# Will this change to a Trainium2 kernel pass its check?

The kernel runs 3 model parts in a row (pe, gru, lumina) on the 8 cores of one Trainium2 chip. It is written with Tile and Bass and kept as a source tree under src/, which a build step joins into one file. The check builds it, runs it in the instruction-level simulator with the race detector on, and compares the outputs with a reference. The source before the change passes.

## The change

~~~diff
--- a/src/common/rope.py
+++ b/src/common/rope.py
@@ -1,23 +1,27 @@
 from src.common.names import ALU, P
 class Tables:
-    def __init__(self, wide, banks):
-        self.wide, self.banks, self.turned, self.copied = wide, banks, {}, {}
-    def add(self, k, angles, out):
-        nc, sb, g = k.nc, k.sb, len(self.copied)
-        n, slot = angles.shape[1], 4 * (g % 2)
-        k.pool.after(k.pe, self.turned.get(g - 2))
-        for h in range(2):
-            src = angles.unsqueeze(3).broadcast_to([P, n, 32, 2])
-            spread = k.pool.mark(nc.gpsimd.tensor_copy(self.wide[:, slot : slot + n, h], src))
-        ps = sb.bank_bf(self.banks[g % 2])
+    def __init__(self, wide, bank):
+        self.wide, self.bank, self.turned, self.copied = wide, bank, 0, 0
+    def add(self, k, jobs):
+        nc, sb = k.nc, k.sb
+        k.pool.after(k.pe, self.turned)
+        for i, (angles, _) in enumerate(jobs):
+            n = angles.shape[1]
+            for h in range(2):
+                src = angles.unsqueeze(3).broadcast_to([P, n, 32, 2])
+                spread = k.pool.mark(nc.gpsimd.tensor_copy(self.wide[:, 4 * i : 4 * i + n, h], src))
         k.pe.after(k.pool, spread)
-        k.pe.after(k.act, self.copied.get(g - 2))
-        for t in range(n):
-            src = self.wide[:, slot + t].rearrange("p h i two -> p (h i two)")
-            inst = nc.tensor.transpose(ps[:, t * P : (t + 1) * P], src, sb.k_ident[:, :])
-        self.turned[g] = k.pe.mark(inst)
-        k.act.after(k.pe, self.turned[g])
-        self.copied[g] = k.act.mark(nc.scalar.copy(out, ps[:, 0 : n * P].rearrange("p (t c b) -> p t c b", c=8, b=16)))
+        k.pe.after(k.act, self.copied)
+        ps = sb.bank_bf(self.bank)
+        for i, (angles, _) in enumerate(jobs):
+            for t in range(angles.shape[1]):
+                src = self.wide[:, 4 * i + t].rearrange("p h i two -> p (h i two)")
+                inst = nc.tensor.transpose(ps[:, (4 * i + t) * P : (4 * i + t + 1) * P], src, sb.k_ident[:, :])
+        self.turned = k.pe.mark(inst)
+        k.act.after(k.pe, self.turned)
+        for i, (angles, out) in enumerate(jobs):
+            cols = ps[:, 4 * i * P : (4 * i + angles.shape[1]) * P]
+            self.copied = k.act.mark(nc.scalar.copy(out, cols.rearrange("p (t c b) -> p t c b", c=8, b=16)))
 class Turn:
     cos = sin = done = turned = None
 def rotate(k, raw, raw_mark, n, cos, sin, bank, bank_free, t1, t2, before, outs, adder):
--- a/src/lumina/enter.py
+++ b/src/lumina/enter.py
@@ -3,7 +3,7 @@
 from src.common.names import ALU, P
 from src.lumina import load, mod
 from src.lumina.config import EPS, KC, SHIFT_A, XC
-BANK_X, BANK_N, BANKS_ANGLES = 5, 6, (4, 7)
+BANK_X, BANK_N, BANK_ANGLES = 5, 6, 7
 def turn(k, rows, mark, bank, out, copier):
     ps = k.sb.bank_bf(bank)[:, 0 : XC * 32]
     k.pe.after(*mark)
@@ -43,10 +43,9 @@
     for line, mark in free:
         k.pe.after(line, mark)
     batch.done(k.pool)
-    tables = rope.Tables(sb.l_angx, BANKS_ANGLES)
-    for i, out in enumerate((sb.l_cosT, sb.l_sinT)):
-        tables.add(k, sb.l_angn[:, i], out[:, :].rearrange("p (c s b) -> p s c b", s=2, b=16))
-    return tables.copied[1]
+    angles = rope.Tables(sb.l_angx, BANK_ANGLES)
+    angles.add(k, [(sb.l_angn[:, i], out[:, :].rearrange("p (c s b) -> p s c b", s=2, b=16)) for i, out in enumerate((sb.l_cosT, sb.l_sinT))])
+    return angles.copied
 def blank(k):
     nc, sb = k.nc, k.sb
     nc.vector.memset(sb.l_qa[64:128, :, :], 0.0)
--- a/src/pe/first.py
+++ b/src/pe/first.py
@@ -3,6 +3,7 @@
 from src.pe.config import CHUNKS, TILES, columns
 LAST = {3: 0, 7: 1, 9: 2}
 ROTATE = {8: 0, 10: 1, 12: 2}
+ANGLES = {6: 0, 9: 1, 11: 2}
 IDLE = {1: 3, 2: 3, 3: 3, 7: 2, 9: 2}
 def blank(k):
     nc, sb = k.nc, k.sb
@@ -15,8 +16,7 @@
     p.blank = blank(k)
     tables.use(k, tables.GATES)
     loads.consts.done(k.pe)
-    jobs = [(sb.pe_angn[:, i, c[0] : c[0] + c[1]], columns(out, c)) for c in CHUNKS for i, out in enumerate((sb.pe_cosT, sb.pe_sinT))]
-    angles = rope.Tables(sb.pe_angx, (4, 5))
+    angles = rope.Tables(sb.pe_angx, project.BANK_SPARE)
     norm.stats(k, n, 0, loads.x[0])
     norm.rows(k, n, 0)
     norm.stats(k, n, 1, loads.x[1])
@@ -30,17 +30,18 @@
             norm.rows(k, n, t)
         if t - 1 < TILES:
             norm.scale(k, n, t - 1)
+            k.pe.after(k.act, angles.copied)
             norm.turn(k, n, t - 1, (0, 1), project.BANK_SPARE, IDLE.get(t - 1, 0))
         if t == 3:
             scaled, bias = project.fold(k, loads.qkv, loads.early)
-        if 5 <= t < 8:
+        i = ANGLES.get(t)
+        if i is not None:
             loads.angles.done(k.pool)
-            angles.add(k, *jobs[2 * t - 10])
-            angles.add(k, *jobs[2 * t - 9])
+            c = CHUNKS[i]
+            angles.add(k, [(sb.pe_angn[:, a, c[0] : c[0] + c[1]], columns(out, c)) for a, out in enumerate((sb.pe_cosT, sb.pe_sinT))])
         i = ROTATE.get(t)
         if i is not None:
-            k.pe.after(k.act, angles.copied[5])
-            project.turn(k, p, i, CHUNKS[i], angles.copied[5], k.dve if i == 2 else k.pool)
+            project.turn(k, p, i, CHUNKS[i], angles.copied, k.dve if i == 2 else k.pool)
             project.values(k, p, i, CHUNKS[i], marks[i][2], bias)
         i = LAST.get(t - 1)
         if i is not None:
~~~

## Review

The change merges the rope angle transposes into one bank per phase and moves the PE-phase calls. This first look asks how src/pe/first.py orders statistics, turns, angle tables and rotations before the change.

~~~text
$ cat -n src/pe/first.py | sed -n '1,70p'
1	from src.common import rope, tables
2	from src.pe import norm, project
3	from src.pe.config import CHUNKS, TILES, columns
4	LAST = {3: 0, 7: 1, 9: 2}
5	ROTATE = {8: 0, 10: 1, 12: 2}
6	IDLE = {1: 3, 2: 3, 3: 3, 7: 2, 9: 2}
7	def blank(k):
8	    nc, sb = k.nc, k.sb
9	    k.pool.chain(nc.gpsimd.memset(sb.pe_va[:, :, 64:192], 1.0))
10	    k.pool.chain(nc.gpsimd.memset(sb.pe_qa[64:128, :, :], 0.0))
11	    return k.pool.chain(nc.gpsimd.memset(sb.pe_ka[64:128, :, :], 1.0))
12	def run(k, loads):
13	    sb = k.sb
14	    n, p = norm.Norm(), project.Chunks()
15	    p.blank = blank(k)
16	    tables.use(k, tables.GATES)
17	    loads.consts.done(k.pe)
18	    jobs = [(sb.pe_angn[:, i, c[0] : c[0] + c[1]], columns(out, c)) for c in CHUNKS for i, out in enumerate((sb.pe_cosT, sb.pe_sinT))]
19	    angles = rope.Tables(sb.pe_angx, (4, 5))
20	    norm.stats(k, n, 0, loads.x[0])
21	    norm.rows(k, n, 0)
22	    norm.stats(k, n, 1, loads.x[1])
23	    norm.rows(k, n, 1)
24	    norm.scale(k, n, 0)
25	    norm.turn(k, n, 0, (0, 1), project.BANK_SPARE, 10)
26	    marks = {}
27	    for t in range(2, TILES + 3):
28	        if t < TILES:
29	            norm.stats(k, n, t, loads.x[t])
30	            norm.rows(k, n, t)
31	        if t - 1 < TILES:
32	            norm.scale(k, n, t - 1)
33	            norm.turn(k, n, t - 1, (0, 1), project.BANK_SPARE, IDLE.get(t - 1, 0))
34	        if t == 3:
35	            scaled, bias = project.fold(k, loads.qkv, loads.early)
36	        if 5 <= t < 8:
37	            loads.angles.done(k.pool)
38	            angles.add(k, *jobs[2 * t - 10])
39	            angles.add(k, *jobs[2 * t - 9])
40	        i = ROTATE.get(t)
41	        if i is not None:
42	            k.pe.after(k.act, angles.copied[5])
43	            project.turn(k, p, i, CHUNKS[i], angles.copied[5], k.dve if i == 2 else k.pool)
44	            project.values(k, p, i, CHUNKS[i], marks[i][2], bias)
45	        i = LAST.get(t - 1)
46	        if i is not None:
47	            marks[i] = project.products(k, p, i, CHUNKS[i], [(k.act, n.copied[t - 1]), (k.dve, scaled)])
48	            project.raw(k, p, i, CHUNKS[i][3], marks[i])
49	    k.norms, p.last = n, marks[2][2]
50	    return p
~~~

The loop runs t from 2 to TILES+2, with angle additions at t 5 to 7 and rotations at t 8, 10, 12; the old PE wait used copied[5]. This look asks which banks src/pe/project.py uses and what waits on them, including BANK_SPARE.

~~~text
$ cat -n src/pe/project.py | sed -n '1,80p'
1	from src.common import rope
2	from src.common.names import ACT, ALU, P
3	from src.pe.config import CHUNKS, KC
4	BANK_Q, BANK_K, BANKS_TURN, BANK_V, BANK_SPARE = 2, 3, (4, 5), 6, 7
5	def fold(k, weights, early):
6	    nc, sb = k.nc, k.sb
7	    weights.done(k.pe)
8	    early.done(k.pe)
9	    ps, pv = sb.bank(BANK_Q), sb.bank(BANK_K)[:, 0:P]
10	    for i in range(2):
11	        for c in range(KC):
12	            nc.tensor.matmul(ps[:, i : i + 1], lhsT=sb.w_qkv[:, i, c], rhs=sb.v_ba[:, c : c + 1], start=(c == 0), stop=False)
13	        inst = nc.tensor.matmul(ps[:, i : i + 1], lhsT=sb.v_bqkv[:, i], rhs=sb.k_ones[0:1, 0:1], start=False, stop=True)
14	    qk = k.pe.mark(inst)
15	    for c in range(KC):
16	        nc.tensor.matmul(pv, lhsT=sb.v_ba[:, c : c + 1].broadcast_to([P, P]), rhs=sb.w_qkv[:, 2, c], start=(c == 0), stop=False)
17	    v = k.pe.mark(nc.tensor.matmul(pv, lhsT=sb.k_ones[0:1, :], rhs=sb.v_bqkv[:, 2], start=False, stop=True))
18	    early.done(k.dve)
19	    gains = k.dve.mark(nc.vector.tensor_copy(sb.v_gaf[:, :], sb.v_ga[:, :]))
20	    k.dve.after(k.pe, qk)
21	    nc.vector.tensor_copy(sb.v_cqk[:, :], ps[:, 0:2])
22	    k.act.after(k.pe, v)
23	    bias = k.act.mark(nc.scalar.copy(sb.pe_cvb[:, :], pv))
24	    k.dve.after(k.pe, v)
25	    k.dve.after(k.dve, gains)
26	    for c in range(KC):
27	        inst = nc.vector.tensor_scalar_mul(sb.w_qkv[:, :, c], sb.w_qkv[:, :, c], sb.v_gaf[:, c : c + 1])
28	    return k.dve.mark(inst), bias
29	class Chunks:
30	    def __init__(self):
31	        self.raw, self.turns, self.values = {}, {}, {}
32	def products(k, s, i, chunk, ready):
33	    nc, sb = k.nc, k.sb
34	    _, _, t0, n, _, _ = chunk
35	    for line, mark in ready:
36	        k.pe.after(line, mark)
37	    marks = []
38	    for which, bank in enumerate((BANK_Q, BANK_K)):
39	        ps = sb.bank(bank)[:, 0:n]
40	        k.pe.after(k.act, s.raw.get((i - 1, which)))
41	        for c in range(KC):
42	            inst = nc.tensor.matmul(ps, lhsT=sb.w_qkv[:, which, c], rhs=sb.pe_hT[:, c, t0 : t0 + n], start=(c == 0), stop=(c == KC - 1))
43	        marks.append(k.pe.mark(inst))
44	    ps = sb.bank(BANK_V)[:, 0:n]
45	    k.pe.after(k.dve, s.values.get(i - 1))
46	    for t in range(n // P):
47	        for c in range(KC):
48	            at = t0 + t * P
49	            inst = nc.tensor.matmul(ps[:, t * P : (t + 1) * P], lhsT=sb.pe_hT[:, c, at : at + P], rhs=sb.w_qkv[:, 2, c], start=(c == 0), stop=(c == KC - 1))
50	    marks.append(k.pe.mark(inst))
51	    return marks
52	def raw(k, s, i, n, marks):
53	    for which, bank in enumerate((BANK_Q, BANK_K)):
54	        k.act.after(k.pe, marks[which])
55	        before = s.turns.get((i - 1, which))
56	        if before:
57	            k.act.after(k.pool, before.cos)
58	        s.raw[i, which] = k.act.mark(
59	            k.nc.scalar.activation(out=k.sb.pe_qb[:, which, 0:n], in_=k.sb.bank(bank)[:, 0:n], func=ACT.Identity, bias=k.sb.v_cqk[:, which : which + 1], scale=1.0)
60	        )
61	def turn(k, s, i, chunk, tables, adder):
62	    sb = k.sb
63	    _, _, t0, n, _, _ = chunk
64	    cols = slice(t0, t0 + n)
65	    k.pool.after(k.act, tables)
66	    k.dve.after(k.act, tables)
67	    for which, dst in enumerate((sb.pe_qa, sb.pe_ka)):
68	        outs = [(slice(0, 64), dst[0:64, 0, cols]), (slice(64, 128), dst[0:64, 1, cols])]
69	        before = s.turns.get((i - 1, which))
70	        s.turns[i, which] = rope.rotate(
71	            k, sb.pe_qb[:, which, 0:n], (k.act, s.raw[i, which]), n, sb.pe_cosT[:, cols], sb.pe_sinT[:, cols], BANKS_TURN[which],
72	            (k.dve, before.sin if before else None), sb.pe_t1[:, which, 0:n], sb.pe_t2[:, which, 0:n], before, outs, adder,
73	        )
74	def values(k, s, i, chunk, mark, bias):
75	    nc, sb = k.nc, k.sb
76	    _, _, t0, n, _, _ = chunk
77	    ps = sb.bank(BANK_V)[:, 0:n].rearrange("p (t f) -> p t f", f=P)
78	    a, tiles = t0 // P, n // P
79	    k.dve.after(k.pe, mark)
80	    k.dve.after(k.act, bias)
~~~

The loop of src/pe/first.py showed norm.turn given BANK_SPARE and an idle count on nearly each pass. This look asks what norm.turn writes into BANK_SPARE, on which engine, and with which waits.

~~~text
$ cat -n src/pe/norm.py | sed -n '1,80p'
1	from src.common import consts
2	from src.common.warm import warm
3	from src.common.names import ALU, P
4	from src.pe.config import CHUNKS, EPS, KC
5	class Norm:
6	    def __init__(self):
7	        self.stats, self.roots, self.rows, self.turned, self.copied = {}, {}, {}, {}, {}
8	def stats(k, s, t, x_batch):
9	    nc, sb, slot = k.nc, k.sb, t % 3
10	    x = sb.pe_x[:, t]
11	    x_batch.done(k.dve)
12	    nc.vector.bn_stats(sb.v_st[:, slot, 0], x[:, 0:512])
13	    m = k.dve.mark(nc.vector.bn_stats(sb.v_st[:, slot, 1], x[:, 512:1024]))
14	    k.dve.after(k.dve, m)
15	    s.stats[t] = k.dve.mark(nc.vector.bn_aggr(sb.v_mv[:, slot], sb.v_st[:, slot].rearrange("p a b -> p (a b)")))
16	def rows(k, s, t):
17	    nc, sb, slot = k.nc, k.sb, t % 3
18	    rs = sb.v_rs[:, slot : slot + 1]
19	    k.pool.after(k.dve, s.stats[t])
20	    k.pool.chain(nc.gpsimd.tensor_scalar_add(rs, sb.v_mv[:, slot, 1:2], EPS))
21	    s.roots[t] = k.pool.mark(consts.inverse_root(k, rs, 1))
22	def scale(k, s, t):
23	    nc, sb, slot = k.nc, k.sb, t % 3
24	    k.dve.after(k.pool, s.roots[t])
25	    k.dve.after(k.dve, s.stats[t])
26	    k.dve.after(k.pe, s.turned.get(t - 4))
27	    s.rows[t] = k.dve.mark(
28	        nc.vector.tensor_scalar(out=sb.pe_hn[:, t % 4], in0=sb.pe_x[:, t], scalar1=sb.v_mv[:, slot, 0:1], scalar2=sb.v_rs[:, slot : slot + 1], op0=ALU.subtract, op1=ALU.mult)
29	    )
30	def turn(k, s, t, banks, spare, idle):
31	    nc, sb, bank = k.nc, k.sb, banks[t % 2]
32	    ps = sb.bank_bf(bank).rearrange("p (k t) -> p k t", k=KC)
33	    warm(k, spare, idle)
34	    k.pe.after(k.dve, s.rows[t])
35	    k.pe.after(k.act, s.copied.get(t - 2))
36	    for c in range(KC):
37	        inst = nc.tensor.transpose(ps[:, c], sb.pe_hn[:, t % 4, c:1024:KC], sb.k_ident[:, :])
38	    s.turned[t] = k.pe.mark(inst)
39	    first, blocks, at, n, _, _ = CHUNKS[min(t // 4, 2)]
40	    dst = sb.pe_hT[:, :, at : at + n].rearrange("p k (c i b) -> p k i c b", c=8, i=blocks)[:, :, t - first]
41	    k.act.after(k.pe, s.turned[t])
42	    s.copied[t] = k.act.mark(nc.scalar.copy(dst, ps.rearrange("p k (c b) -> p k c b", b=16)))
~~~

Idle matmuls go to BANK_SPARE, bank 7, before the turns whose idle count is not zero, and turn transposes go to banks 0 and 1. Hazards: angle results in bank 7 overwritten by idle matmuls or others; raw, rotate and values waits; wide reuse. This look asks what rope.rotate waits on.

~~~text
$ cat -n src/common/rope.py | sed -n '1,60p'
1	from src.common.names import ALU, P
2	class Tables:
3	    def __init__(self, wide, banks):
4	        self.wide, self.banks, self.turned, self.copied = wide, banks, {}, {}
5	    def add(self, k, angles, out):
6	        nc, sb, g = k.nc, k.sb, len(self.copied)
7	        n, slot = angles.shape[1], 4 * (g % 2)
8	        k.pool.after(k.pe, self.turned.get(g - 2))
9	        for h in range(2):
10	            src = angles.unsqueeze(3).broadcast_to([P, n, 32, 2])
11	            spread = k.pool.mark(nc.gpsimd.tensor_copy(self.wide[:, slot : slot + n, h], src))
12	        ps = sb.bank_bf(self.banks[g % 2])
13	        k.pe.after(k.pool, spread)
14	        k.pe.after(k.act, self.copied.get(g - 2))
15	        for t in range(n):
16	            src = self.wide[:, slot + t].rearrange("p h i two -> p (h i two)")
17	            inst = nc.tensor.transpose(ps[:, t * P : (t + 1) * P], src, sb.k_ident[:, :])
18	        self.turned[g] = k.pe.mark(inst)
19	        k.act.after(k.pe, self.turned[g])
20	        self.copied[g] = k.act.mark(nc.scalar.copy(out, ps[:, 0 : n * P].rearrange("p (t c b) -> p t c b", c=8, b=16)))
21	class Turn:
22	    cos = sin = done = turned = None
23	def rotate(k, raw, raw_mark, n, cos, sin, bank, bank_free, t1, t2, before, outs, adder):
24	    nc, sb, r = k.nc, k.sb, Turn()
25	    r.adder = adder
26	    ps = sb.bank(bank)[:, 0:n]
27	    for line in (k.pe, k.pool):
28	        line.after(*raw_mark)
29	    k.pe.after(*bank_free)
30	    r.turned = k.pe.mark(nc.tensor.matmul(ps, lhsT=sb.k_turn[:, :], rhs=raw, start=True, stop=True))
31	    if before:
32	        k.pool.after(before.adder, before.done)
33	        k.dve.after(before.adder, before.done)
34	    r.cos = k.pool.mark(nc.gpsimd.tensor_mul(t1, raw, cos))
35	    k.dve.after(k.pe, r.turned)
36	    r.sin = k.dve.mark(nc.vector.tensor_mul(t2, ps, sin))
37	    adder.after(k.pool, r.cos)
38	    adder.after(k.dve, r.sin)
39	    for rows, dst in outs:
40	        inst = adder.e.tensor_tensor(out=dst, in0=t1[rows], in1=t2[rows], op=ALU.add)
41	        r.done = k.pool.chain(inst) if adder is k.pool else k.dve.mark(inst)
42	    return r
~~~

The lines of norm.turn showed warm called on the spare bank without a wait of its own. This look asks where in src/ warm is defined and called, and which lines name a bank, so that other users of bank 7 appear.

~~~text
$ grep -rnE 'warm\(|BANK[A-Z_]* *=|BANK[A-Z_]*, BANK|BANKS?_[A-Z]+.* = |BANK_SPARE' src
src/pe/first.py:25:    norm.turn(k, n, 0, (0, 1), project.BANK_SPARE, 10)
src/pe/first.py:33:            norm.turn(k, n, t - 1, (0, 1), project.BANK_SPARE, IDLE.get(t - 1, 0))
src/pe/norm.py:33:    warm(k, spare, idle)
src/pe/output.py:4:BANKS = (0, 1, 2, 3)
src/pe/output.py:5:BANKS_NORM = (4, 5)
src/pe/layer.py:39:    k.cols = vectors.turn(k, loads.late, project.BANK_SPARE)
src/pe/layer.py:42:    warm(k, 5, 12)
src/pe/layer.py:51:            warm(k, 6, 8)
src/pe/mlp.py:6:BANKS = (0, 1, 2, 3, 6, 7, 4, 5)
src/pe/mlp.py:7:BANKS_ROWS = (4, 7)
src/pe/project.py:4:BANK_Q, BANK_K, BANKS_TURN, BANK_V, BANK_SPARE = 2, 3, (4, 5), 6, 7
src/pe/project.py:38:    for which, bank in enumerate((BANK_Q, BANK_K)):
src/pe/project.py:53:    for which, bank in enumerate((BANK_Q, BANK_K)):
src/pe/attention.py:5:BANKS_MAX, BANKS_SCORE, BANKS_OUT = (0, 2), (4, 5), (6, 7)
src/gru/state.py:3:BANK_A, BANK_B = 5, 6
src/gru/steps.py:5:BANKS_A, BANKS_B, BANK_SPARE = (0, 1), (2, 3), 7
src/gru/steps.py:89:            warm(k, BANK_SPARE, 9)
src/common/warm.py:1:def warm(k, bank, count):
src/common/arena.py:3:BANK = 512
src/lumina/output.py:6:BANKS, BANK_SUM, BANKS_NORM, BANK_SPARE = (0, 1, 2, 6), 7, (3, 4), 5
src/lumina/output.py:25:    warm(k, BANK_SPARE, 20)
src/lumina/output.py:39:        lambda i: warm(k, BANK_SPARE, (4, 6)[i]),
src/lumina/output.py:44:    warm(k, BANK_SPARE, 16)
src/lumina/layer.py:4:BANK_SPARE = 7
src/lumina/layer.py:24:    warm(k, BANK_SPARE, 8)
src/lumina/mlp.py:4:BANKS_GATE, BANKS_UP, BANKS_DOWN, BANK_SUM, BANK_ROWS = (0, 2), (1, 6), (3, 4, 5, 7), 0, 1
src/lumina/project.py:4:BANKS_MEAN, BANKS_V = (3, 4, 5), (6, 7)
src/lumina/mod.py:4:BANK = 7
src/lumina/enter.py:6:BANK_X, BANK_N, BANKS_ANGLES = 5, 6, (4, 7)
src/lumina/attention.py:4:BANKS_MAX, BANK_ROWS, BANKS_SCORE, BANKS_OUT = (3, 4, 5), (6, 7), (0, 1, 2), (3, 4, 5)
~~~

The grep placed BANK = 512 at line 3 of src/common/arena.py. This look asks how large a bank is in bfloat16 columns.

~~~text
$ cat -n src/common/arena.py | sed -n '1,60p'
1	from src.common.names import BF, F32, P
2	FIRST, END = 16512, 229344
3	BANK = 512
4	STAGES = ("start", "qkv", "att", "wo", "up", "down", "gru", "gru_out", "l_in", "l_qkv", "l_att", "l_wo", "l_ff", "l_down", "end")
5	WIDTH = {BF: 2, F32: 4}
6	def row_bytes(shape, dtype):
7	    n = WIDTH[dtype]
8	    for d in shape[1:]:
9	        n *= d
10	    return n
11	def clash(a, b):
12	    (_, at_a, shape_a, type_a, from_a, to_a), (_, at_b, shape_b, type_b, from_b, to_b) = a, b
13	    bytes_meet = at_a < at_b + row_bytes(shape_b, type_b) and at_b < at_a + row_bytes(shape_a, type_a)
14	    stage = STAGES.index
15	    return bytes_meet and stage(from_a) <= stage(to_b) and stage(from_b) <= stage(to_a)
16	class Arena:
17	    def __init__(self, nc, rows):
18	        self.rows = list(rows)
19	        for i, a in enumerate(self.rows):
20	            assert a[1] % 32 == 0 and FIRST + a[1] + row_bytes(a[2], a[3]) <= END, a
21	            for b in self.rows[:i]:
22	                assert not clash(a, b), (a, b)
23	        self._whole = {}
24	        for name, at, shape, dtype, _, _ in self.rows:
25	            self._whole[name] = nc.alloc_sbuf_tensor_at(name, list(shape), dtype, offset=FIRST + at)
26	            setattr(self, name, self._whole[name])
27	        self._psum = nc.alloc_psum_tensor("psum_banks", [P, 8 * BANK], F32)
28	    def whole(self, names):
29	        shapes = {name: shape for name, _, shape, _, _, _ in self.rows}
30	        return [*(self._whole[n][tuple(slice(None) for _ in shapes[n])] for n in names), self._psum[:, :]]
31	    def bank(self, first, count=1):
32	        return self._psum[:, first * BANK : (first + count) * BANK]
33	    def bank_bf(self, first, count=1):
34	        return self.bank(first, count).bitcast(BF)
~~~

The arena lines showed 512 float32 words per bank, so 1024 bfloat16 columns. src/pe/first.py imports columns from src/pe/config.py, along with CHUNKS and TILES. This look asks how many tiles each chunk has and which tokens its columns cover.

~~~text
$ cat -n src/pe/config.py | sed -n '1,40p'
1	from src.common.names import CORES, P
2	TOKENS, WIDTH, HIDDEN = 1280, 1024, 4096
3	KC = WIDTH // P
4	HEAD = 64
5	TILES = TOKENS // P
6	OWN = TOKENS // CORES
7	SLOTS = 16
8	EPS = 1e-5
9	SCALE = 0.125
10	CHUNKS = ((0, 4, 0, 512, 64, 0), (4, 4, 512, 512, 64, 64), (8, 2, 1024, 256, 32, 128))
11	def columns(ap, chunk):
12	    _, blocks, at, n, _, _ = chunk
13	    return ap[:, at : at + n].rearrange("p (c i b) -> p i c b", c=CORES, i=blocks)
~~~

The grep showed src/pe/layer.py line 39 giving BANK_SPARE to vectors.turn and warm calls at lines 42 and 51. This look asks what precedes and follows the PE phase on bank 7.

~~~text
$ cat -n src/pe/layer.py | sed -n '1,80p'
1	from src.common import consts, tables, vectors
2	from src.common.lines import Batch
3	from src.common.warm import warm
4	from src.gru import layer as gru_layer
5	from src.lumina import layer as lumina_layer
6	from src.lumina import load as lumina_load
7	from src.lumina import mod
8	from src.pe import attention, first, load, mlp, output, project
9	from src.pe.config import TILES
10	class Loads:
11	    def __init__(self, k):
12	        tc = k.tc
13	        self.early, self.late, self.consts, self.qkv = (Batch(tc, n) for n in ("early", "late", "consts", "qkv"))
14	        self.angles, self.own = Batch(tc, "angles"), Batch(tc, "own")
15	        self.x = [Batch(tc, f"x{t}") for t in range(TILES)]
16	def start(k):
17	    loads = Loads(k)
18	    load.x_tiles(k, loads.x)
19	    consts.load(k, loads.consts)
20	    load.projection_weights(k, loads.qkv)
21	    vectors.load_early(k, loads.early)
22	    load.angles(k, loads.angles)
23	    vectors.load_late(k, loads.late)
24	    return loads
25	def run(k):
26	    nc, sb = k.nc, k.sb
27	    loads = start(k)
28	    loads.x[TILES - 1].done(k.sp)
29	    for key, out, in_ in (*load.output_weights(k), *load.up_weights(k), *load.down_weights(k)[:4]):
30	        k.stream.push(key, out, in_)
31	    projected = first.run(k, loads)
32	    for which in range(2):
33	        k.sp.after(projected.turns[2, which].adder, projected.turns[2, which].done)
34	    load.own_rows(k, loads.own)
35	    for key, out, in_ in load.down_weights(k)[4:]:
36	        k.stream.push(key, out, in_, [(k.dve, k.norms.rows[TILES - 1])])
37	    for key, out, in_ in lumina_load.mod_weights(k)[:1]:
38	        k.stream.push(key, out, in_, [(k.pe, projected.last)])
39	    k.cols = vectors.turn(k, loads.late, project.BANK_SPARE)
40	    silu = mod.condition(k, (k.pool, k.cols))
41	    s = attention.run(k, projected)
42	    warm(k, 5, 12)
43	    x_mark = output.own_transposed(k, loads.own, (2, 3), (s.max_ring.read[s.max_ring.count - 1],) * 2)
44	    for key, out, in_ in lumina_load.mod_weights(k)[1:]:
45	        k.stream.push(key, out, in_, [(k.dve, x_mark)])
46	    def idle(i):
47	        if i == 0:
48	            k.pe.after(k.dve, s.divided[2, 1])
49	            k.mod = mod.columns(k, silu, 0, 9)
50	        else:
51	            warm(k, 6, 8)
52	            mod.send(k, k.mod)
53	    h2 = output.run(k, x_mark, s, idle)
54	    tables.use(k, tables.GELU)
55	    act, x2_mark = mlp.up(k, h2)
56	    tables.use(k, tables.GATES)
57	    for line in (k.act, k.dve):
58	        k.x.departed(line, k.x.sent)
59	    gru_layer.prefetch(k)
60	    lumina_layer.prefetch_early(k)
61	    entry = gru_layer.Entry(k, gru_layer.small_loads(k, [(k.pe, k.wo_done)]))
62	    return mlp.down(k, act, x2_mark, entry.chunk), entry
~~~

The grep placed warm at line 1 of src/common/warm.py. This look asks how many columns of the bank the idle matmuls write and whether any engine reads them.

~~~text
$ cat -n src/common/warm.py | sed -n '1,20p'
1	def warm(k, bank, count):
2	    rhs = k.sb.k_mats[:, :, :].rearrange("p a b -> p (a b)")
3	    for _ in range(count):
4	        k.nc.tensor.matmul(k.sb.bank(bank), lhsT=k.sb.k_ident[:, :], rhs=rhs, start=True, stop=True)
~~~

In src/pe/layer.py line 39 runs after first.run and passes bank 7, while chunk 2's angle copies at t 11 have no later PE wait in the changed loop. This look asks where vectors.py sets its bank, waits and columns.

~~~text
$ grep -rnE . src/common/vectors.py
1:from src.common.names import ALU, BF, F32, P
2:LIST = (
3:    ("pe_b_o", 8), ("pe_ls_a", 8), ("pe_g_m", 8), ("pe_b_m", 8), ("pe_b_down", 8), ("pe_ls_m", 8), ("pe_b_up", 32),
4:    ("lumina_b_mod", 9), ("lumina_cond", 12),
5:)
6:HEADS = (("lumina_gq", "lumina_g_qn", "lumina_g_qn"), ("lumina_gk", "lumina_g_kn", "lumina_g_kn"), ("lumina_gqk", "lumina_g_qn", "lumina_g_kn"))
7:COL, _n = {}, 0
8:for _name, _rows in LIST:
9:    COL[_name] = (_n, _rows)
10:    _n += _rows
11:for _name, _a, _b in HEADS:
12:    COL[_name] = (_n, 1)
13:    _n += 1
14:N_ALL = _n
15:ROWS = (
16:    ("v_rows", 1792, (P, P), BF, "start", "att"),
17:    ("v_cols", 2048, (P, P), F32, "start", "end"),
18:    ("v_bols", 2560, (P, 8), F32, "start", "end"),
19:    ("v_bdls", 2592, (P, 8), F32, "start", "end"),
20:    ("v_ba", 2624, (P, 8), BF, "start", "end"),
21:    ("v_ga", 1536, (P, 8), BF, "start", "end"),
22:    ("v_gaf", 1568, (P, 8), F32, "start", "end"),
23:    ("v_cqk", 2656, (P, 2), F32, "start", "end"),
24:    ("v_st", 1600, (P, 3, 2, 6), F32, "start", "end"),
25:    ("v_mv", 1760, (P, 3, 2), F32, "start", "end"),
26:    ("v_rs", 3840, (P, 3), F32, "start", "end"),
27:)
28:def col(k, name, i=0, count=1):
29:    at, rows = COL[name]
30:    assert i + count <= rows
31:    return k.sb.v_cols[:, at + i : at + i + count]
32:def rows_of(ap):
33:    flat = ap[:, :].flatten() if len(ap.shape) == 2 else ap[:]
34:    return flat.rearrange("(r p) -> r p", p=P)
35:def load_early(k, batch):
36:    sb, ins, engine = k.sb, k.ins, k.nc.scalar
37:    batch.load(engine, sb.v_ga[:, :], ins["pe_g_a"][:].rearrange("(p c) -> p c", c=8))
38:    batch.load(engine, sb.v_ba[:, :], ins["pe_b_a"][:].rearrange("(p c) -> p c", c=8))
39:    for i, name in enumerate(("pe_b_q", "pe_b_k", "pe_b_v")):
40:        batch.load(engine, sb.v_bqkv[:, i], ins[name][:].rearrange("(r p) -> r p", r=1))
(57 lines in all)
~~~

The grep stopped at line 40 of src/common/vectors.py, with turn still unseen. This look asks what turn writes in bank 7 and whether PE waits on ACT before it.

~~~text
$ cat -n src/common/vectors.py | sed -n '41,57p'
41	def load_late(k, batch):
42	    ins, engine = k.ins, k.nc.sync
43	    for name, n in LIST:
44	        batch.load(engine, k.sb.v_rows[COL[name][0] : COL[name][0] + n, :], rows_of(ins[name]))
45	    for name, a, b in HEADS:
46	        at = COL[name][0]
47	        for i, src in enumerate((a, b)):
48	            batch.load(engine, k.sb.v_rows[at : at + 1, 64 * i : 64 * i + 64], ins[src][:].rearrange("(r p) -> r p", r=1))
49	def turn(k, batch, bank):
50	    nc, sb = k.nc, k.sb
51	    n = N_ALL
52	    ps = sb.bank_bf(bank)[:, 0:n]
53	    batch.done(k.pe)
54	    k.act.after(k.pe, k.pe.mark(nc.tensor.transpose(ps, sb.v_rows[0:n, :], sb.k_ident[0:n, 0:n])))
55	    k.pool.after(k.act, k.act.mark(nc.scalar.copy(sb.v_cols[:, 0:n], ps)))
56	    nc.gpsimd.tensor_mul(sb.v_bols[:, :], col(k, "pe_b_o", 0, 8), col(k, "pe_ls_a", 0, 8))
57	    return k.pool.chain(nc.gpsimd.tensor_mul(sb.v_bdls[:, :], col(k, "pe_b_down", 0, 8), col(k, "pe_ls_m", 0, 8)))
~~~

vectors.turn transposes into the first N_ALL bank 7 columns after only batch.done on PE; its listed rows sum to 104, inside chunk 2's cosine columns 0 to 255. The lines of src/pe/project.py ended at 80 in values, with the rest of its body and its mark unseen. This look asks what else values waits for, and on which engine, after the rotation of chunk 2.

~~~text
$ cat -n src/pe/project.py | sed -n '74,100p'
74	def values(k, s, i, chunk, mark, bias):
75	    nc, sb = k.nc, k.sb
76	    _, _, t0, n, _, _ = chunk
77	    ps = sb.bank(BANK_V)[:, 0:n].rearrange("p (t f) -> p t f", f=P)
78	    a, tiles = t0 // P, n // P
79	    k.dve.after(k.pe, mark)
80	    k.dve.after(k.act, bias)
81	    for h, at in ((0, 0), (1, 192)):
82	        add = sb.pe_cvb[:, 64 * h : 64 * h + 64].unsqueeze(1).broadcast_to([P, tiles, 64])
83	        inst = nc.vector.tensor_tensor(out=sb.pe_va[:, a : a + tiles, at : at + 64], in0=ps[:, :, 64 * h : 64 * h + 64], in1=add, op=ALU.add)
84	    s.values[i] = k.dve.mark(inst)
~~~

The PE wait removed from src/pe/first.py line 42 has no replacement for chunk 2's copies before src/pe/layer.py line 39. Does the check report a bank 7 conflict there?

## Verdict

1. The change puts both angle tables in bank 7, moves their additions to t 6, 9 and 11, and drops the PE wait on copied[5].
2. Before, angles used banks 4 and 5, and the PE wait at t 8 (first.py line 42) came after the last copies at t 7. Bank 7 held idle matmuls, then vectors.turn.
3. Now the new PE wait before norm.turn guards idle matmuls while t-1 is below TILES (10). add waits for earlier copies. Nothing covers chunk 2's copies, issued at t 11.
4. At t 12, rope.rotate makes PE wait for raw[2] (ACT, issued at t 10) and for turns[1].sin (DVE, t 10). Both precede those copies. project.values waits on DVE only.
5. layer.py line 39 then runs vectors.turn. PE waits only for the late batch and transposes into bank 7 columns 0 to 103 (6*8+32+9+12+3 = 104), while ACT may still read cosine columns 0 to 255. That fires as a PE write against an ACT read.
6. Capacity: 8 tiles of 128 fit 1024 columns. Wide reuse waits for turned. Rotations at t 8, 10 and 12 follow their copies. Waits point to earlier program positions, so a deadlock is unlikely.

Forecast: data race.

## The check

~~~text
tile_stack_pe_gru_lumina.py: 44 modules, 1703 lines
E   concourse.bass_interp.WorkerRaceCondition: Worker process crashed during simulation: 1 (exit code 1), 2 (exit code 1), 3 (exit code 1), 4 (exit code 1), 5 (exit code 1), 6 (exit code 1), 7 (exit code 1), 8 (exit code 1)
E   Worker 1 raised bass_rust.PsumBankConflict: PSUM bank conflict (core 0): Activation READ(psum_banks) and the earlier PE WRITE(psum_banks) both use PSUM bank 7, partitions 0-31, and nothing orders them: the earlier instruction is PE instruction #285 and engine Activation is only synchronized with PE instructions through #282. Two engines may not access one 2048-byte PSUM bank within the same 32-partition quadrant at the same time, reads included and whether or not their bytes overlap (here partitions 0-127 on PE and 0-127 on Activation): the bank is one single-ported RAM per partition and the hardware does not arbitrate. On trn2 the NEFF runs to completion and NRT reports TRAINIUM_NC_ERROR_TYPE_PSUM_COLLISION (NRT_EXEC_COMPLETED_WITH_ERR, code 1004), a colliding read can return corrupted data and a colliding Activation or DVE write is mostly dropped; measured for every pairing of a PE write, an Activation read or write and a DVE read or write in one block, clean across quadrants and across banks. Order the two with a semaphore wait, or put them on different banks. (neuron-cc's sch
E   Prior Instruction I-877 :  PE Matmult wait:S[batch_late]>=240 out=[dt.bfloat16@psum_banks_set+7168:[[8192, 128], [1, 104]]] in=[dt.bfloat16@timed_kernel/k_mats_101_set:[[512, 104], [1, 104]], dt.bfloat16@timed_kernel/v_rows_105_set:[[128, 104], [1, 128]]] start_tensor_calc=True stop_tensor_calc=True is_transpose=True tile_size=(128, 128) tile_position=(0, 0)  update:S[line_pe]++1 layer=timed_kernel
E   Current Instruction I-836 : ACT TensorCopy wait:S[line_pe]>=28 out=[dt.bfloat16@timed_kernel/pe_cosT_131_set+1024:[[1280, 128], [16, 2], [32, 8], [1, 16]]] in=[dt.bfloat16@psum_banks_set+7168:[[8192, 128], [1, 256]]]  update:S[line_act]++1 layer=timed_kernel
E   Prior WRITE AP: PhysicalAccessPattern(ap=[[8192, 128], [1, 104]], offset=7168, dtype=dt.bfloat16, dynamic_ap_info=None, memref='psum_banks', memsetref='psum_banks_set', shape_register=None, bass_ap=None)
E   Current READ AP: PhysicalAccessPattern(ap=[[8192, 128], [1, 256]], offset=7168, dtype=dt.bfloat16, dynamic_ap_info=None, memref='psum_banks', memsetref='psum_banks_set', shape_register=None, bass_ap=None)
E   Prior Instruction Traceback:
E     File "test_sim_stack_pe_gru_lumina.py", line 1161, in test_tile_stack_pe_gru_lumina
E       _rtest()
E     File "test_sim_stack_pe_gru_lumina.py", line 867, in test_tile_stack_pe_gru_lumina
E       _ret = tile_stack_pe_gru_lumina_kernel(tc, ins, outs)
E     File "src/main.py:35, in tile_stack_pe_gru_lumina_kernel
E       schedule__run(k)
E     File "src/schedule.py:12, in schedule__run
E       y, entry = pe_layer__run(k)
E     File "src/pe/layer.py:39, in pe_layer__run
E       k.cols = common_vectors__turn(k, loads.late, pe_project__BANK_SPARE)
E     File "src/common/vectors.py:54, in common_vectors__turn
E       k.act.after(k.pe, k.pe.mark(nc.tensor.transpose(ps, sb.v_rows[0:n, :], sb.k_ident[0:n, 0:n])))
E   Current Instruction Traceback:
E     File "test_sim_stack_pe_gru_lumina.py", line 1161, in test_tile_stack_pe_gru_lumina
E       _rtest()
E     File "test_sim_stack_pe_gru_lumina.py", line 867, in test_tile_stack_pe_gru_lumina
E       _ret = tile_stack_pe_gru_lumina_kernel(tc, ins, outs)
E     File "src/main.py:35, in tile_stack_pe_gru_lumina_kernel
E       schedule__run(k)
E     File "src/schedule.py:12, in schedule__run
E       y, entry = pe_layer__run(k)
E     File "src/pe/layer.py:31, in pe_layer__run
E       projected = pe_first__run(k, loads)
E     File "src/pe/first.py:41, in pe_first__run
E       angles.add(k, [(sb.pe_angn[:, a, c[0] : c[0] + c[1]], pe_config__columns(out, c)) for a, out in enumerate((sb.pe_cosT, sb.pe_sinT))])
E     File "src/common/rope.py:24, in add
E       self.copied = k.act.mark(nc.scalar.copy(out, cols.rearrange("p (t c b) -> p t c b", c=8, b=16)))
E   (The other workers' errors are in this exception's `raised`, and on stderr.)
1 failed
~~~

## Finding the cause

The check did report the bank 7 conflict at src/pe/layer.py line 39. The message names the ACT read at rope.py line 24 and the PE write at vectors.py line 54, with only the late batch awaited. Does a PE wait for the last angle copy after the loop in first.py cure it?

PsumBankConflict names the PE transpose at src/common/vectors.py line 54, which writes bank 7 columns 0 to 103 after waiting for batch_late, and the ACT copy at src/common/rope.py line 24, which reads chunk 2's cosine columns 0 to 255 of bank 7. ACT is synchronized with PE through #282, while the write is #285. The copies are issued at t 11. At t 12 the rotation makes PE wait for raw[2] on ACT and chunk 1's sine marks on DVE, both from t 10. The change moved the angles to project.BANK_SPARE, which vectors.turn reuses, and removed the PE wait on copied[5]; its new wait before norm.turn stops once t-1 reaches TILES. A PE wait after the loop restores the order.

~~~diff
--- a/src/pe/first.py
+++ b/src/pe/first.py
@@ -47,6 +47,7 @@
         if i is not None:
             marks[i] = project.products(k, p, i, CHUNKS[i], [(k.act, n.copied[t - 1]), (k.dve, scaled)])
             project.raw(k, p, i, CHUNKS[i][3], marks[i])
+    k.pe.after(k.act, angles.copied)
     k.norms, p.last = n, marks[2][2]
     return p
 
~~~

The check likely passes: PE waits for the last ACT copy of chunk 2 before vectors.turn writes bank 7. The wait comes after the rotations of chunk 2, so they are not delayed, and it points to ACT work issued earlier, so no deadlock is expected.

~~~text
tile_stack_pe_gru_lumina.py: 44 modules, 1704 lines
Relative error of output 0 in the simulator: 2.944e-03
Relative error of output 1 in the simulator: 3.911e-03
Relative error of output 2 in the simulator: 4.379e-03
1 passed
~~~

## Why

In the changed src/pe/first.py, chunk 2's angle tables are transposed into PSUM bank 7 at t 11, and ACT copies them out at src/common/rope.py line 24. The new PE wait on angles.copied sits under t - 1 < TILES, so it does not follow those copies, and the marks that the rotation at t 12 names for PE are from t 10. Then vectors.turn has PE wait for batch_late and transpose into bank 7 at src/common/vectors.py line 54. The check raised PsumBankConflict on this pair; with one PE wait on angles.copied added after the loop, it passed.

Where PE waited for ACT's last angle copy of the pe part before the next other user wrote the angle banks (4 and 5 before the change, 7 in the passing version), the check passed; without that wait it failed.

Read before the verdict: src/pe/first.py:1-70, src/pe/project.py:1-80, src/pe/norm.py:1-80, src/common/rope.py:1-60, src/common/arena.py:1-60, src/pe/config.py:1-40, src/pe/layer.py:1-80, src/common/warm.py:1-20, src/common/vectors.py:41-57, src/pe/project.py:74-100.
